# Will this change to a Trainium2 kernel pass its check?

The kernel runs 3 model parts in a row (starcoder3, gmlpb, pe) on the 8 cores of one Trainium2 chip. It is written with Tile and Bass and kept as a source tree under src/, which a build step joins into one file. The check builds it, runs it in the instruction-level simulator with the race detector on, and compares the outputs with a reference. The source before the change passes.

## The change

~~~diff
--- a/src/gmlp/enter.py
+++ b/src/gmlp/enter.py
@@ -41,7 +41,7 @@
         for j in range(3):
             c = 1536 * side + 512 * j
             i, ps = s.m["seeded"][j] if side else _seed(s, b, c, ring)
-            pe.wait(s.m["ghT"], s.m["win", b])
+            pe.wait(s.m["ghT"], s.m["win", b, side])
             for k in range(4):
                 for h in (0, 1):
                     last = pe.e.matmul(ps[64 * h : 64 * h + 64, :256], lhsT=s.ghT[:, k], rhs=s.win[b][:, k, c + 256 * h : c + 256 * h + 256], start=False, stop=k == 3)
--- a/src/gmlp/order.py
+++ b/src/gmlp/order.py
@@ -1,43 +1,43 @@
 from src.gmlp import enter, gate, plan, pos
 from src.pe import plan as eplan
 from src.star import down
-from src.star.order import fill, settle
+from src.star.order import fill
 def run(s):
     ring, big, s.down_ring = s.banks.ring(1, 2), s.banks.ring(3, 4, 0), s.banks.ring(5, 6, 7)
     x, ready = s.y0[:64, :512], list(s.m["y0", 0])
     for b in (0, 1):
         enter.norm_in(s, b, x, ready)
-        fill(s, 2)
-        if b == 0:
-            down.own(s, 0, range(4, 5), s.down_ring, s.act)
+        fill(s, 11)
         enter.turn(s, b, ring)
         enter.seed(s, b, big)
+        fill(s, 2)
         enter.project(s, b, big)
         if b == 0:
-            win0_over = (s.pe, s.pe.n)
-            plan.load_win1(s, (2,), s.m["sv"])
+            plan.load_win1(s, 1, (0, 1), [s.m["sv"], (s.pe, s.pe.n)])
+            down.own(s, 0, range(4, 5), s.down_ring, s.act)
         else:
-            eplan.load(s, ("w_o",), s.m["sv"])
-        pos.turn(s, b, ring, s.act)
-        fill(s, 4 if b else 5)
+            down.settle(s)
+            down.send(s, 1, after=s.m["sv"])
+        fill(s, 8)
+        pos.turn(s, b, ring)
+        fill(s, 8)
         gate.mix(s, b, big)
         if b == 0:
-            plan.load_win1(s, (3,), s.m["gate"])
+            plan.load_win1(s, 1, (2, 3), [s.m["gate"]])
+            plan.load_win1(s, 0, range(4), ())
             plan.load_rest1(s)
+            down.send_rows(s, 0, [s.m["gate"]])
+        else:
+            down.send(s, 2, after=s.m["gate"])
         gate.seed(s, b, big, x, ready)
-        fill(s, 3)
+        fill(s, 15)
         out = (s.gX, s.y1)[b]
         ready = gate.leave(s, b, s.banks.ring(1, 2, 3), out)
-        if b == 0:
-            settle(s)
-            down.send_rows(s, 0)
-            s.sp.wait(win0_over, (s.pe, s.pe.n))
-            eplan.load(s, ("w_k", "w_q"), None)
         x = out
-    eplan.load(s, ("w_v",), s.m["gate"])
+    eplan.load(s, ("w_up",), [s.m["gate"]])
     gate.send(s, ready)
-    settle(s)
-    eplan.load(s, ("w_up", "w_down"), s.m["all1", 0])
+    down.settle(s)
+    eplan.load(s, ("w_down",), [s.m["all1", 0]])
     eplan.load_scale(s, s.els, "ls_a", None)
     eplan.load_scale(s, s.elm, "ls_m", None)
     s.m["block1_over"] = [(s.pe, s.pe.n), (s.dve, s.dve.n), (s.act, s.act.n)]
--- a/src/gmlp/plan.py
+++ b/src/gmlp/plan.py
@@ -2,9 +2,8 @@
 from src.common.plan import region
 from src.gmlp.config import N
 def place(s):
-    f, c, a = region(s, "F"), region(s, "C", 6144), region(s, "A")
-    s.win = [f.take("win0", [128, 4, 3072]), a.take("win1", [128, 4, 3072])]
-    s.wout = [c.take("wout0", [128, 12, 512]), a.take("wout1", [128, 12, 512])]
+    s.win = [region(s, "F").take(f"win{b}", [128, 4, 3072]) for b in (0, 1)]
+    s.wout = [region(s, "C", 6144).take("wout0", [128, 12, 512]), region(s, "E", 15360).take("wout1", [128, 12, 512])]
     d = region(s, "D")
     s.wpos_raw = d.take("wpos_raw", [128, 4, 512])
     old = region(s, "G", s.xown_byte)
@@ -22,7 +21,7 @@
     s.bin_rows, s.bout_rows = [s.rows_a, s.rows_c], [s.rows_a[96:97, :512], s.rows_a[96:97, 512:]]
 def load_first(s, after):
     st, ins = s.stream, s.ins
-    s.m["win", 0] = st.slices(s.win[0], rows(ins[N + "w_in0"]), 1, after)
+    s.m["win", 0, 0] = s.m["win", 0, 1] = st.slices(s.win[0], rows(ins[N + "w_in0"]), 1, after)
     s.m["wout", 0] = st.slices(s.wout[0], rows(ins[N + "w_out0"]), 6)
 def _rows(s, out, b):
     return [s.stream.load(out[32 * i : 32 * i + 1, :], b[i * 1024 : (i + 1) * 1024].unsqueeze(0)) for i in range(3)]
@@ -36,14 +35,13 @@
     s.m["gsbs"] = []
     for b in (0, 1):
         s.m["gsbs"] += [st.load(s.gs[b], ins[N + f"g_s{b}"].partition_broadcast(128)), st.load(s.bs[b], ins[N + f"b_s{b}"].partition_broadcast(128))]
-    load_win1(s, (0, 1), None)
-def load_win1(s, ks, after):
-    s.sp.wait(after)
-    w = rows(s.ins[N + "w_in1"])
+    s.m["wout", 1] = st.slices(s.wout[1], rows(ins[N + "w_out1"]), 6)
+def load_win1(s, side, ks, after):
+    s.sp.wait(*after)
+    w, c = rows(s.ins[N + "w_in1"]), slice(1536 * side, 1536 * side + 1536)
     for k in ks:
-        s.m.setdefault(("win", 1), []).append(s.stream.load(s.win[1][:, k : k + 1], w[:, k : k + 1]))
+        s.m.setdefault(("win", 1, side), []).append(s.stream.load(s.win[1][:, k : k + 1, c], w[:, k : k + 1, c]))
 def load_rest1(s):
     s.m["bin", 1] = _rows(s, s.rows_c, s.ins[N + "b_in1"])
     s.m["wpos", 1] = s.stream.load(s.wpos_raw, rows(s.ins[N + "w_pos1"]), s.m["pos_turned", 0])
-    s.m["wout", 1] = s.stream.slices(s.wout[1], rows(s.ins[N + "w_out1"]), 6)
 
--- a/src/gmlp/pos.py
+++ b/src/gmlp/pos.py
@@ -1,8 +1,9 @@
 from src.common.banks import half
-def turn(s, b, ring, clock):
+def turn(s, b, ring):
     pe, reads = s.pe, []
     s.m["posT", b] = []
     for p in range(4):
+        clock = (s.act, s.dve)[p % 2]
         i, ps = ring.take(pe)
         pe.wait(s.m["wpos", b], s.m["ident"])
         for r in range(4):
--- a/src/pe/mlp.py
+++ b/src/pe/mlp.py
@@ -32,7 +32,7 @@
                 last = pe.e.matmul(ps, lhsT=s.ehid[:, k, t * 128 : (t + 1) * 128], rhs=s.ew["w_down"][:, k, j * 512 : (j + 1) * 512], start=k == 0, stop=k == 3)
             done = pe.mark(last)
             clock = s.dve if t % 2 else s.act
-            clock.wait(done, *s.m["down_over"])
+            clock.wait(done, *s.m["block1_over"])
             out = s.epart[:, t, j * 512 : (j + 1) * 512]
             mark = clock.mark(clock.e.copy(out, ps) if clock is s.act else clock.e.tensor_copy(out, ps))
             ring.give(b, mark)
@@ -42,7 +42,7 @@
     dve = s.dve
     bias = (s.c["ones"][96:97, :48], s.rows_c[96:97, :], s.m["ebd"])
     b, ps, mark = fold_halves(s, s.egot, range(TILES), 512, [s.m["egot", 0], s.m["egot", 1]], ring, bias)
-    dve.wait(mark, s.m["els_m"], s.m["ex2s"], *s.m["down_over"])
+    dve.wait(mark, s.m["els_m"], s.m["ex2s"])
     for j in range(2):
         js = slice(512 * j, 512 * j + 512)
         m = dve.mark(dve.e.tensor_tensor(s.y2[:, js], ps[64 * j : 64 * j + 48, :], s.elm[:, js], ALU.mult))
--- a/src/pe/order.py
+++ b/src/pe/order.py
@@ -2,30 +2,34 @@
 from src.common.kit import ACT
 from src.pe import attend, enter, mlp, out, plan, qkv
 from src.star import down
-from src.star.order import fill, settle
+from src.star.order import fill
 def run(s):
     B = s.banks.ring
+    own = lambda j, ring=s.down_ring, clock=s.act: down.own(s, j, range(5), ring, clock)
     consts.build_late(s)
     s.preload(ACT.Exp)
     qkv.tables(s, B(1, 2))
-    fill(s, 4)
+    fill(s, 31)
+    own(1)
     enter.own_columns(s, s.pid["pool"])
     plan.store_y1(s)
+    down.send(s, 3, after=s.m["all1", 0])
     enter.normalise(s, [B(i) for i in (1, 2, 3, 4)])
-    settle(s)
-    for j in (1, 2, 3, 4):
-        down.send(s, j, after=s.m["all1", 0])
+    down.send(s, 4)
+    fill(s, 5)
     big, small = B(1, 2), B(3, 4)
-    sr, tr, mr = B(6, 7), B(3, 4), B(5)
+    sr, tr, mr = B(0, 7), B(3, 4), B(1)
     k, q = qkv.block(s, "w_k", big), qkv.block(s, "w_q", big)
     qkv.evacuate(s, "w_k", k, big, small)
     v = qkv.block(s, "w_v", big)
     qkv.evacuate(s, "w_q", q, big, small)
     qkv.evacuate(s, "w_v", v, big, small)
+    s.down_ring = B(5, 6, 2)
     for u in range(9):
         if u < 6:
             attend.scores(s, u, sr)
             attend.start(s, u, sr)
+            fill(s, 3)
         if 1 <= u < 7:
             attend.finish(s, u - 1)
         if u == 1:
@@ -37,26 +41,24 @@
     attend.send(s)
     s.preload(ACT.Gelu_apprx_tanh)
     fill(s, 99)
-    s.m["down_over"] = [(s.pe, s.pe.n)]
+    down.settle(s)
     own_ring, out_ring = B(0, 5), B(1, 2)
-    own = lambda j: down.own(s, j, range(5), own_ring, s.act)
-    own(1)
+    own(2, own_ring)
+    down.send_rows(s, 1, [s.m["emixall"]])
+    down.send(s, 5)
+    own(3, own_ring)
     out.weight_sums(s, B(4))
     for t in range(3):
         out.tile(s, t, out_ring)
     out.send_stats(s)
     out.send_x2(s, B(3))
-    own(2)
-    down.send_rows(s, 1)
-    own(3)
+    own(4, own_ring)
     out.statistics(s, [B(6), B(7)])
-    down.send(s, 5, after=s.m["eh2"])
+    down.send_rows(s, 2, [s.m["eh2"]])
     mlp.up(s, B(1, 2, 3, 4))
     out.send_residual(s)
-    own(4)
-    down.send_rows(s, 2)
+    own(5, own_ring)
+    down.send_rows(s, 3)
     mlp.down(s, B(4, 5, 6, 7))
-    own(5)
-    down.send_rows(s, 3)
     mlp.own(s, B(1, 2))
 
--- a/src/pe/plan.py
+++ b/src/pe/plan.py
@@ -1,26 +1,33 @@
 from src.common import softmax
 from src.common.clock import Ring
-from src.common.kit import F32, rows
+from src.common.kit import BF, F32, rows
 from src.common.plan import region
 from src.pe.config import N, T, D, TILES
 def place(s):
-    f, a, c, b = region(s, "F"), region(s, "A"), region(s, "C", 6144), region(s, "B")
-    s.ew = {n: f.take("e" + n, [128, k, m]) for n, k, m in (("w_k", 8, 128), ("w_q", 8, 128), ("w_v", 8, 128), ("w_o", 8, 128), ("w_up", 8, 512), ("w_down", 4, D))}
+    f, a, c, d = region(s, "F"), region(s, "A"), region(s, "C", 6144), region(s, "D")
+    s.ew = {n: a.take("e" + n, [128, k, m]) for n, k, m in (("w_k", 8, 128), ("w_q", 8, 128), ("w_v", 8, 128), ("w_o", 8, 128), ("w_up", 8, 512), ("w_down", 4, D))}
     s.all1 = c.take("all1", [128, 4, 512])
     s.emixall = c.take("emixall", [128, 8, T])
     s.els = c.take("els", [128, 128])
-    s.ehT, s.eh2, s.ex2s = a.take("ehT", [128, 8, T]), a.take("eh2", [128, 8, T]), a.take("ex2s", [48, 8, 128])
-    s.eq, s.ek, s.evT = (a.take(n, [128, T]) for n in ("eq", "ek", "evT"))
-    s.ev = a.take("ev", [128, TILES, 128])
-    s.exn = Ring([a.take(f"exn{i}", [128, 512]) for i in range(3)])
-    s.epT = Ring([a.take(f"epT{i}", [128, TILES, T]) for i in range(2)])
-    s.e_soft = softmax.rings(a, "esm", T)
-    s.emix, s.ehown = a.take("emix", [128, T]), a.take("ehown", [128, T])
-    s.ex2, s.exown = a.take("ex2", [128, TILES, 128]), a.take("exown", [128, TILES, 128])
-    s.ehid = a.take("ehid", [128, 4, T])
-    s.ehn = Ring([a.take(f"ehn{i}", [128, 128]) for i in range(2)])
+    under = lambda x, name, shape, dtype=F32: region(s, "F", x).take(name, shape, dtype)
+    at = a.at_ - a.first
+    s.etmp = Ring([region(s, "A", at + 3072 * i).take(f"etmp{i}", [128, 2, T], F32) for i in range(2)])
+    s.ehT, s.eh2 = a.take("ehT", [128, 8, T]), a.take("eh2", [128, 8, T])
+    s.erows = under(f.at_ - f.first, "erows", [2, 2, T], BF)
+    s.eq, s.ek, s.evT = (f.take(n, [128, T]) for n in ("eq", "ek", "evT"))
+    s.ev = f.take("ev", [128, TILES, 128])
+    s.espread = under(f.at_ - f.first, "espread", [128, 2, T])
+    s.exn = Ring([f.take(f"exn{i}", [128, 512]) for i in range(3)])
+    s.epT = Ring([f.take(f"epT{i}", [128, TILES, T]) for i in range(2)])
+    s.e_soft = softmax.rings(f, "esm", T)
+    s.ewide = [None, under(f.at_ - f.first, "ewide1", [128, TILES, 128], BF)]
+    s.ehown, s.emix = f.take("ehown", [128, T]), f.take("emix", [128, T])
+    s.ex2, s.exown = f.take("ex2", [128, TILES, 128]), f.take("exown", [128, TILES, 128])
+    s.ehid, s.ex2s = f.take("ehid", [128, 4, T]), f.take("ex2s", [48, 8, 128])
+    s.ehn = Ring([f.take(f"ehn{i}", [128, 128]) for i in range(2)])
+    assert f.at_ - f.first <= 24 * 1024
     s.ejunk = region(s, "F", 24 * 1024 + 1792).take("ejunk", [128, 128])
-    s.epart, s.egot, s.y2 = b.take("epart", [128, TILES, D]), b.take("egot", [128, TILES, D]), b.take("y2", [48, D])
+    s.epart, s.egot, s.y2 = d.take("epart", [128, TILES, D]), d.take("egot", [128, TILES, D]), d.take("y2", [48, D])
     s.elm = region(s, "E", 28672).take("elm", [48, D])
     s.ebo = region(s, "F", 24 * 1024 + 1536).take("ebo", [1, 128])
     s.all2 = [s.nc.dram_tensor(f"all2_{h}", [T, 512], s.y2.dtype) for h in range(2)]
@@ -30,13 +37,11 @@
     s.eraw = [g.take(f"eraw{i}", [128, TILES, 32]) for i in range(2)]
     q = region(s, "G", s.xown_byte, s.xown_byte + 4096)
     r = region(s, "G", s.xown_byte + 8192, s.q_byte)
-    s.ewide = [r.take("ewide0", [128, TILES, 128]), region(s, "A", 30592).take("ewide1", [128, TILES, 128])]
+    s.ewide[0] = r.take("ewide0", [128, TILES, 128])
     s.e_rope = [Ring([x.take(f"erope_{n}{i}", [128, T]) for i in range(2)]) for n, x in zip("sab", (q, q, r))]
     s.est, s.egot_st, s.etot = q.take("est", [128, TILES, 2], F32), q.take("egot_st", [128, 8, TILES, 2], F32), q.take("etot", [128, TILES, 2], F32)
-    s.etmp = Ring([region(s, "A", 3072 * i).take(f"etmp{i}", [128, 2, T], F32) for i in range(2)])
-    s.espread = region(s, "A", 17408).take("espread", [128, 2, T], F32)
     s.egb, s.egw, s.evals = q.take("egb", [128, 8, 2]), q.take("egw", [128, 4, 2], F32), q.take("evals", [128, TILES, 2], F32)
-    s.ehilo, s.erows = q.take("ehilo", [128, TILES, 2, 2]), region(s, "A", 14336).take("erows", [2, 2, T])
+    s.ehilo = q.take("ehilo", [128, TILES, 2, 2])
     s.esmall, s.eln = q.take("esmall", [128, 3, TILES], F32), q.take("eln", [128, TILES, 8], F32)
 def load_early(s, after):
     st, ins = s.stream, s.ins
@@ -44,7 +49,7 @@
     s.m["ebo"] = st.load(s.ebo, ins[N + "b_o"].unsqueeze(0))
     s.m["ebd"] = st.load(s.rows_c[96:97, :], ins[N + "b_down"].unsqueeze(0))
 def load(s, names, after):
-    s.sp.wait(after)
+    s.sp.wait(*after)
     for n in names:
         s.m["e", n] = s.stream.slices(s.ew[n], rows(s.ins[N + n]), 8)
 def load_scale(s, out, name, after):
--- a/src/star/down.py
+++ b/src/star/down.py
@@ -2,22 +2,22 @@
 from src.common.kit import ALU, rows
 from src.common.plan import region
 from src.star.config import N, CHUNKS, TILES, D
-GROUPS = ((0, 1), (1, 2), (3, 3))
+SLOTS = 3
 ROWS = ((0, 1), (1, 2), (3, 2), (5, 1))
 def place(s):
-    s.wd = region(s, "B").take("wd", [128, 6, D])
-    e = region(s, "E")
-    one = e.take("part1", [128, TILES, 1024])
+    b = region(s, "B")
+    s.wd = [b.take(f"wd{j}", [128, 6, 512]) for j in range(6)]
     s.bd80 = region(s, "E").take("bd80", [80, D])
-    s.part = [region(s, "E", 10240).take("part0", [128, TILES, 512]), one, e.take("part2", [128, TILES, 1536])]
+    s.part = [region(s, "E", 5120 * (j % SLOTS)).take(f"part{j}", [128, TILES, 512]) for j in range(6)]
     s.got = [region(s, "G", s.xown_byte).take("got0", [128, TILES, 512])]
-    d = region(s, "D")
-    s.got += [d.take(f"got{j}", [128, TILES, 512]) for j in range(1, 6)]
+    s.got += [region(s, "B", 6144 * (j - 1)).take(f"got{j}", [128, TILES, 512]) for j in range(1, 5)]
+    s.got += [region(s, "D", 14336).take("got5", [128, TILES, 512])]
     s.y0 = region(s, "C").take("y0", [80, D])
     s.all0 = [s.nc.dram_tensor(f"all0_{r}", [640, 512 * n], s.y0.dtype) for r, (_, n) in enumerate(ROWS)]
 def load(s, after):
     s.m["bd80"] = s.stream.load(s.bd80, s.ins[N + "b_down"].partition_broadcast(80), after)
-    s.m["wd"] = s.stream.slices(s.wd, rows(s.ins[N + "w_down"]), 1)
+    w = rows(s.ins[N + "w_down"])
+    s.m["wd"] = [s.stream.load(s.wd[j], w[:, :, 512 * j : 512 * j + 512]) for j in range(6)]
 def send_residual(s):
     s.m["x2s"] = s.exchange.scatter("x2", s.x2s, s.x2, "R (S p) i f -> S (i p) R f", [s.m["x2", t] for t in range(TILES)])
     s.m["residual_sent"] = s.exchange.read
@@ -27,33 +27,35 @@
     s.m["x2b"] = s.dve.mark(s.dve.e.tensor_tensor(x, x, s.bd80, ALU.add))
 def partial(s, j, t, ring, clock):
     pe = s.pe
-    g = next(i for i, (f, n) in enumerate(GROUPS) if f <= j < f + n)
-    at = 512 * (j - GROUPS[g][0])
     c = next(i for i, (f, n) in enumerate(CHUNKS) if f <= t < f + n)
     b, ps = ring.take(pe)
-    pe.wait(s.m["hid", c])
+    pe.wait(s.m["hid", c], s.m["wd"][j])
     for k in range(6):
-        pe.wait(s.m["wd"][k])
-        last = pe.e.matmul(ps, lhsT=s.hid[:, k, t * 128 : (t + 1) * 128], rhs=s.wd[:, k, j * 512 : (j + 1) * 512], start=k == 0, stop=k == 5)
+        if k:
+            yield
+        last = pe.e.matmul(ps, lhsT=s.hid[:, k, t * 128 : (t + 1) * 128], rhs=s.wd[j][:, k], start=k == 0, stop=k == 5)
     done = pe.mark(last)
     def empty():
-        over = (s.m["mixall_read"], s.m.get("x2b"), s.m["part_sent", 0] if g == 2 else None)
+        over = (s.m["mixall_read"], s.m.get("x2b"), s.m["part_sent", j - SLOTS] if j >= SLOTS else None)
         clock.wait(done, *over)
-        out = s.part[g][:, t, at : at + 512]
+        out = s.part[j][:, t]
         mark = clock.mark(clock.e.copy(out, ps) if clock is s.act else clock.e.tensor_copy(out, ps))
         ring.give(b, mark)
-        s.m.setdefault(("partial", g), {})[j, t] = mark
-    return empty
+        s.m["partial", j, t] = mark
+    s.unsettled = empty
+    yield
+def settle(s):
+    empty, s.unsettled = s.unsettled, None
+    if empty:
+        empty()
 def send(s, j, t0=0, n=TILES, after=None):
-    g, first = next((i, f) for i, (f, w) in enumerate(GROUPS) if f <= j < f + w)
-    at = slice(512 * (j - first), 512 * (j - first) + 512)
-    marks = [m for (jj, t), m in s.m["partial", g].items() if jj == j and t0 <= t < t0 + n]
+    marks = [s.m["partial", j, t] for t in range(t0, t0 + n)]
     if (j, t0) == (0, 0):
         marks.append(s.exchange.signal("free", [s.m["residual_sent"], *s.m["h_read"]]))
     tiles = slice(t0, t0 + n)
-    mark = s.exchange.scatter(f"dn{j}_{t0}", s.got[j][:, tiles], s.part[g][:, tiles, at], "R (S p) i f -> S (R p) i f", [*marks, after])
+    mark = s.exchange.scatter(f"dn{j}_{t0}", s.got[j][:, tiles], s.part[j][:, tiles], "R (S p) i f -> S (R p) i f", [*marks, after])
     s.m.setdefault(("got", j), []).append(mark)
-    s.m.setdefault(("part_sent", g), []).append(s.exchange.read)
+    s.m.setdefault(("part_sent", j), []).append(s.exchange.read)
 def own(s, j, tiles, ring, clock):
     js, first, rows = slice(j * 512, (j + 1) * 512), 16 * tiles[0], 16 * (tiles[-1] + 1)
     res = s.x2s.rearrange("p R f -> p (R f)")[:rows, js]
@@ -64,9 +66,9 @@
     ring.give(b, done)
     s.m["folded", j] = mark
     s.m["y0", j] = [*s.m.get(("y0", j), []), done]
-def send_rows(s, r):
+def send_rows(s, r, after=()):
     f, w = ROWS[r]
     out = s.all0[r][:, :].rearrange("(i s p) f -> s i p f", s=8, p=16)
-    ready = [m for j in range(f, f + w) for m in s.m["y0", j]]
+    ready = [*(m for j in range(f, f + w) for m in s.m["y0", j]), *after]
     s.m["all0", r] = s.exchange.to_root(f"y0_{r}", lambda rank: [(out[rank], s.y0[:, f * 512 : (f + w) * 512])], ready)
 
--- a/src/star/order.py
+++ b/src/star/order.py
@@ -16,7 +16,7 @@
     fold.build(s)
     qkv.pad_weights(s)
     s.m["half"] = s.pool.mark(s.pool.e.memset(s.half, -0.5))
-    s.turn_ring = B(5, 6, 7)
+    s.turn_ring, s.unsettled = B(5, 6, 7), None
     first.stats(s, 0)
     first.sum_on_act(s, 2)
     first.normalise(s, 0)
@@ -137,27 +137,28 @@
         up.block(s, 1, m, ring)
         if m == 4:
             for t in range(2):
-                down.partial(s, 0, t, s.down_ring, (s.dve, s.act)[t % 2])()
+                _partial(s, t)
             down.send(s, 0, 0, 2)
     up_over = [(s.pe, s.pe.n), (s.act, s.act.n)]
     for t in (2, 3):
-        down.partial(s, 0, t, s.down_ring, (s.dve, s.act)[t % 2])()
+        _partial(s, t)
     down.send(s, 0, 2, 2)
     gplan.load_second(s, up_over, s.m["got", 0])
     eplan.load_early(s, up_over)
-    s.bulk = iter([(0, 4)] + [(j, t) for j in range(1, 6) for t in range(5)])
-    fill(s, 1)
-    settle(s)
-    down.send(s, 0, 4, 1)
-    fill(s, 2)
+    eplan.load(s, ("w_k", "w_q", "w_v", "w_o"), ())
+    s.bulk = _bulk(s)
+    fill(s, 11)
     down.own(s, 0, range(4), s.down_ring, s.act)
+def _partial(s, t):
+    for _ in down.partial(s, 0, t, s.down_ring, (s.dve, s.act)[t % 2]):
+        pass
+    down.settle(s)
+def _bulk(s):
+    for j, t in [(0, 4)] + [(j, t) for j in range(1, 6) for t in range(5)]:
+        down.settle(s)
+        yield from down.partial(s, j, t, s.down_ring, s.act)
 def fill(s, n):
+    down.settle(s)
     for _ in range(n):
-        j, t = next(s.bulk, (None, None))
-        settle(s)
-        if j is None:
-            return
-        s.m["unsettled"] = down.partial(s, j, t, s.down_ring, s.act)
-def settle(s):
-    s.m.pop("unsettled", lambda: None)()
+        next(s.bulk, None)
 
~~~

## Review

The change re-places win1, wout1, the pe weights, the partial slots and got1 to got5. What do the region bounds in src/common/plan.py look like?

~~~text
$ cat -n src/common/plan.py | sed -n '1,80p'
1	from src.common.arena import Region
2	from src.common.kit import KB
3	SPANS = {
4	    "G": (0, 30),
5	    "A": (30, 66),
6	    "B": (66, 102),
7	    "C": (102, 120),
8	    "D": (120, 150),
9	    "E": (150, 180),
10	    "F": (180, 206),
11	}
12	def region(s, span, first=0, last=None):
13	    a, b = SPANS[span]
14	    return Region(s.arena, a * KB + first, a * KB + last if last else b * KB)
~~~

Region spans are A 30 to 66, B 66 to 102, C 102 to 120, D 120 to 150, E 150 to 180, F 180 to 206 KB. What stands in src/star/order.py from line 81 on, with the queue order of the loads?

~~~text
$ cat -n src/star/order.py | sed -n '81,160p'
81	        qkv.rotate(s, 1, j, s.flip_ring)
82	    qkv.receive_kv(s, 1)
83	    qkv.rotate(s, 1, None, s.flip_ring)
84	    qkv.turn_v(s, (3, 4), s.flip_ring)
85	    s.attention = units
86	def _small_loads(s):
87	    raw = Count(s.tc, "tables_raw")
88	    for t, n in ((s.ga, "g_a"), (s.ba, "b_a")):
89	        raw.add(s.act.e.dma_start(out=t, in_=s.ins[N + n].rearrange("(p k) -> p k", p=128)), 16)
90	    for t, n in zip(s.raw_tables, ("cos", "sin")):
91	        s.m["tables_raw"] = raw.add(s.act.e.dma_start(out=t, in_=s.ins[N + n].rearrange("(p t) w -> p t w", p=128)), 16)
92	def _units(s):
93	    for u in range(18):
94	        if u < 15:
95	            attend.scores(s, u, s.score_ring)
96	            attend.start(s, u, s.score_ring)
97	        if u >= 3 and u % 3 == 2:
98	            attend.product(s, (u - 5) // 3, s.mix_ring)
99	            attend.send(s, (u - 5) // 3)
100	        if 1 <= u < 16:
101	            attend.finish(s, u - 1)
102	        if 2 <= u < 17:
103	            attend.turn(s, u - 2, s.flip_ring)
104	        yield
105	def back(s):
106	    B = s.banks.ring
107	    wo = B(0, 1)
108	    for _ in range(5):
109	        next(s.attention)
110	    for t in range(5):
111	        for third, _ in enumerate(out.tile(s, t, wo)):
112	            next(s.attention, None)
113	            if t in (2, 3) and third == 0:
114	                norm2.turn(s, t - 2, s.flip_ring)
115	        norm2.send_stats(s, t)
116	        if t:
117	            norm2.normalise(s, t - 1)
118	    s.preload(ACT.Gelu_apprx_tanh)
119	    s.m["mixall_read"] = [(s.pe, s.pe.n)]
120	    attention_over = [(s.pe, s.pe.n), (s.dve, s.dve.n), (s.act, s.act.n), (s.pool, s.pool.n), *s.m["mix_read"]]
121	    ring = B(2, 3, 4)
122	    up.block(s, 0, 0, ring)
123	    norm2.turn(s, 2, s.flip_ring)
124	    norm2.normalise(s, 4)
125	    up.block(s, 0, 1, ring)
126	    norm2.turn(s, 3, s.flip_ring)
127	    up.block(s, 0, 2, ring)
128	    norm2.turn(s, 4, s.flip_ring)
129	    down.send_residual(s)
130	    for m in range(3, 6):
131	        up.block(s, 0, m, ring)
132	    down.load(s, [s.m["h2", 4], *s.m["mixall_read"], *(s.m["acc", 1, j] for j in range(3)), s.m["vT", 1], s.m["kv_read", 1]])
133	    gplan.load_first(s, attention_over)
134	    down.add_bias(s)
135	    s.down_ring = B(5, 6, 7, 0)
136	    for m in range(6):
137	        up.block(s, 1, m, ring)
138	        if m == 4:
139	            for t in range(2):
140	                down.partial(s, 0, t, s.down_ring, (s.dve, s.act)[t % 2])()
141	            down.send(s, 0, 0, 2)
142	    up_over = [(s.pe, s.pe.n), (s.act, s.act.n)]
143	    for t in (2, 3):
144	        down.partial(s, 0, t, s.down_ring, (s.dve, s.act)[t % 2])()
145	    down.send(s, 0, 2, 2)
146	    gplan.load_second(s, up_over, s.m["got", 0])
147	    eplan.load_early(s, up_over)
148	    s.bulk = iter([(0, 4)] + [(j, t) for j in range(1, 6) for t in range(5)])
149	    fill(s, 1)
150	    settle(s)
151	    down.send(s, 0, 4, 1)
152	    fill(s, 2)
153	    down.own(s, 0, range(4), s.down_ring, s.act)
154	def fill(s, n):
155	    for _ in range(n):
156	        j, t = next(s.bulk, (None, None))
157	        settle(s)
158	        if j is None:
159	            return
160	        s.m["unsettled"] = down.partial(s, j, t, s.down_ring, s.act)
~~~

src/star/order.py line 142 sets up_over from pe and act after the up blocks. The old back() sends tile 4 of got0 at line 151; how does down.own read got0, and which marks does it wait for?

~~~text
$ cat -n src/star/down.py | sed -n '1,75p'
1	from src.common.fold import fold
2	from src.common.kit import ALU, rows
3	from src.common.plan import region
4	from src.star.config import N, CHUNKS, TILES, D
5	GROUPS = ((0, 1), (1, 2), (3, 3))
6	ROWS = ((0, 1), (1, 2), (3, 2), (5, 1))
7	def place(s):
8	    s.wd = region(s, "B").take("wd", [128, 6, D])
9	    e = region(s, "E")
10	    one = e.take("part1", [128, TILES, 1024])
11	    s.bd80 = region(s, "E").take("bd80", [80, D])
12	    s.part = [region(s, "E", 10240).take("part0", [128, TILES, 512]), one, e.take("part2", [128, TILES, 1536])]
13	    s.got = [region(s, "G", s.xown_byte).take("got0", [128, TILES, 512])]
14	    d = region(s, "D")
15	    s.got += [d.take(f"got{j}", [128, TILES, 512]) for j in range(1, 6)]
16	    s.y0 = region(s, "C").take("y0", [80, D])
17	    s.all0 = [s.nc.dram_tensor(f"all0_{r}", [640, 512 * n], s.y0.dtype) for r, (_, n) in enumerate(ROWS)]
18	def load(s, after):
19	    s.m["bd80"] = s.stream.load(s.bd80, s.ins[N + "b_down"].partition_broadcast(80), after)
20	    s.m["wd"] = s.stream.slices(s.wd, rows(s.ins[N + "w_down"]), 1)
21	def send_residual(s):
22	    s.m["x2s"] = s.exchange.scatter("x2", s.x2s, s.x2, "R (S p) i f -> S (i p) R f", [s.m["x2", t] for t in range(TILES)])
23	    s.m["residual_sent"] = s.exchange.read
24	def add_bias(s):
25	    x = s.x2s.rearrange("p R f -> p (R f)")
26	    s.dve.wait(s.m["x2s"], s.m["bd80"])
27	    s.m["x2b"] = s.dve.mark(s.dve.e.tensor_tensor(x, x, s.bd80, ALU.add))
28	def partial(s, j, t, ring, clock):
29	    pe = s.pe
30	    g = next(i for i, (f, n) in enumerate(GROUPS) if f <= j < f + n)
31	    at = 512 * (j - GROUPS[g][0])
32	    c = next(i for i, (f, n) in enumerate(CHUNKS) if f <= t < f + n)
33	    b, ps = ring.take(pe)
34	    pe.wait(s.m["hid", c])
35	    for k in range(6):
36	        pe.wait(s.m["wd"][k])
37	        last = pe.e.matmul(ps, lhsT=s.hid[:, k, t * 128 : (t + 1) * 128], rhs=s.wd[:, k, j * 512 : (j + 1) * 512], start=k == 0, stop=k == 5)
38	    done = pe.mark(last)
39	    def empty():
40	        over = (s.m["mixall_read"], s.m.get("x2b"), s.m["part_sent", 0] if g == 2 else None)
41	        clock.wait(done, *over)
42	        out = s.part[g][:, t, at : at + 512]
43	        mark = clock.mark(clock.e.copy(out, ps) if clock is s.act else clock.e.tensor_copy(out, ps))
44	        ring.give(b, mark)
45	        s.m.setdefault(("partial", g), {})[j, t] = mark
46	    return empty
47	def send(s, j, t0=0, n=TILES, after=None):
48	    g, first = next((i, f) for i, (f, w) in enumerate(GROUPS) if f <= j < f + w)
49	    at = slice(512 * (j - first), 512 * (j - first) + 512)
50	    marks = [m for (jj, t), m in s.m["partial", g].items() if jj == j and t0 <= t < t0 + n]
51	    if (j, t0) == (0, 0):
52	        marks.append(s.exchange.signal("free", [s.m["residual_sent"], *s.m["h_read"]]))
53	    tiles = slice(t0, t0 + n)
54	    mark = s.exchange.scatter(f"dn{j}_{t0}", s.got[j][:, tiles], s.part[g][:, tiles, at], "R (S p) i f -> S (R p) i f", [*marks, after])
55	    s.m.setdefault(("got", j), []).append(mark)
56	    s.m.setdefault(("part_sent", g), []).append(s.exchange.read)
57	def own(s, j, tiles, ring, clock):
58	    js, first, rows = slice(j * 512, (j + 1) * 512), 16 * tiles[0], 16 * (tiles[-1] + 1)
59	    res = s.x2s.rearrange("p R f -> p (R f)")[:rows, js]
60	    b, ps, mark = fold(s, s.got[j], tiles, rows, s.m["got", j], ring, res, s.m["x2b"])
61	    clock.wait(mark)
62	    out, src = s.y0[first:rows, js], ps[first:]
63	    done = clock.mark(clock.e.copy(out, src) if clock is s.act else clock.e.tensor_copy(out, src))
64	    ring.give(b, done)
65	    s.m["folded", j] = mark
66	    s.m["y0", j] = [*s.m.get(("y0", j), []), done]
67	def send_rows(s, r):
68	    f, w = ROWS[r]
69	    out = s.all0[r][:, :].rearrange("(i s p) f -> s i p f", s=8, p=16)
70	    ready = [m for j in range(f, f + w) for m in s.m["y0", j]]
71	    s.m["all0", r] = s.exchange.to_root(f"y0_{r}", lambda rank: [(out[rank], s.y0[:, f * 512 : (f + w) * 512])], ready)
~~~

down.own lists the marks of s.m["got", j] for its fold (line 60), and these come from down.send alone in that file. The shown lines give two places that send got0, lines 141 and 145 (tiles 0 to 3), plus line 151 which the change deletes; no send of tile 4 stands in the new gmlp/order.py or pe/order.py. Which down.send lines exist over src/?

~~~text
$ grep -rnE 'down\.send\(|\.scatter\(|def scatter|def signal|def to_root|xown_byte|q_byte|unsettled' src
src/pe/mlp.py:40:        s.m["egot", j] = s.exchange.scatter(f"edn{j}", s.egot[:, :, j * 512 : (j + 1) * 512], s.epart[:, :, j * 512 : (j + 1) * 512], "R (S p) i f -> S (R p) i f", marks)
src/pe/order.py:17:        down.send(s, j, after=s.m["all1", 0])
src/pe/order.py:53:    down.send(s, 5, after=s.m["eh2"])
src/pe/plan.py:31:    q = region(s, "G", s.xown_byte, s.xown_byte + 4096)
src/pe/plan.py:32:    r = region(s, "G", s.xown_byte + 8192, s.q_byte)
src/pe/out.py:27:    s.m["ex2s"] = s.exchange.scatter("ex2", s.ex2s, s.ex2, "R (S p) i f -> S (i p) R f", [s.m["ex2", t] for t in range(TILES)])
src/schedule.py:43:    s.q_byte = g.at_ - g.first
src/common/exchange.py:22:    def signal(self, name, after=()):
src/common/exchange.py:31:    def scatter(self, name, out, in_, pattern, after=(), **sizes):
src/common/exchange.py:33:    def to_root(self, name, parts_of, after=()):
src/gmlp/gate.py:30:    s.m["gate"] = s.exchange.scatter(f"gate{b}", s.gate, s.mixed, "R (S p) i f -> S (i p) R f", marks)
src/gmlp/plan.py:10:    old = region(s, "G", s.xown_byte)
src/gmlp/enter.py:65:    s.m["sv"] = s.exchange.scatter(f"sv{b}", s.sv, v, "R (i p) (S f) -> S (R p) i f", [done], p=16)
src/star/down.py:13:    s.got = [region(s, "G", s.xown_byte).take("got0", [128, TILES, 512])]
src/star/down.py:22:    s.m["x2s"] = s.exchange.scatter("x2", s.x2s, s.x2, "R (S p) i f -> S (i p) R f", [s.m["x2", t] for t in range(TILES)])
src/star/down.py:54:    mark = s.exchange.scatter(f"dn{j}_{t0}", s.got[j][:, tiles], s.part[g][:, tiles, at], "R (S p) i f -> S (R p) i f", [*marks, after])
src/star/order.py:141:            down.send(s, 0, 0, 2)
src/star/order.py:145:    down.send(s, 0, 2, 2)
src/star/order.py:151:    down.send(s, 0, 4, 1)
src/star/order.py:160:        s.m["unsettled"] = down.partial(s, j, t, s.down_ring, s.act)
src/star/order.py:162:    s.m.pop("unsettled", lambda: None)()
src/star/up.py:7:    q = region(s, "G", s.q_byte)
src/star/out.py:8:    s.xown_byte = g.at_ - g.first
~~~

The complete list shows lines 141, 145 and 151 of src/star/order.py as the sends of got0, and the change deletes 151. Which tiles of got does the fold helper in src/common/fold.py read, and does it wait on anything besides the marks it is given?

~~~text
$ cat -n src/common/fold.py | sed -n '1,50p'
1	from src.common.kit import ALU
2	MIDDLE = 64
3	def build(s):
4	    pool, comb = s.pool, s.comb
5	    mark = pool.mark(pool.e.memset(comb, 0.0))
6	    t = comb[:, MIDDLE : MIDDLE + 16]
7	    for r in range(8):
8	        pool.wait(mark)
9	        mark = pool.mark(pool.e.affine_select(out=t, in_=t, compare_op=ALU.not_equal, fill=1.0, base=-16 * r, pattern=[[-1, 16]], channel_multiplier=1))
10	    s.m["comb"] = mark
11	def window(s, i, rows):
12	    return s.comb[:, MIDDLE - 16 * i : MIDDLE - 16 * i + rows]
13	def fold(s, got, tiles, rows, arrived, ring, residual, ready):
14	    pe, n = s.pe, got.shape[2]
15	    b, ps = ring.take(pe)
16	    o = ps[:rows, :n]
17	    pe.wait(ready, s.m["comb"])
18	    pe.e.matmul(o, lhsT=s.c["ident"][:rows, :rows], rhs=residual, start=True, stop=False)
19	    pe.wait(arrived)
20	    for i in tiles:
21	        last = pe.e.matmul(o, lhsT=window(s, i, rows), rhs=got[:, i], start=False, stop=i == tiles[-1])
22	    return b, o, pe.mark(last)
23	def fold_halves(s, got, tiles, n, arrived, ring, bias):
24	    pe, rows = s.pe, 16 * len(tiles)
25	    ones, row, ready = bias
26	    b, ps = ring.take(pe)
27	    pe.wait(ready)
28	    for h in range(2):
29	        pe.e.matmul(ps[64 * h : 64 * h + rows, :n], lhsT=ones[:, :rows], rhs=row[:, h * n : (h + 1) * n], start=True, stop=False)
30	    pe.wait(*arrived)
31	    for i in tiles:
32	        for h in range(2):
33	            o = ps[64 * h : 64 * h + rows, :n]
34	            last = pe.e.matmul(o, lhsT=window(s, i, rows), rhs=got[:, i, h * n : (h + 1) * n], start=False, stop=i == tiles[-1])
35	    return b, ps, pe.mark(last)
~~~

fold line 17 waits for ready (x2b from own) and the comb mark, line 19 for the marks given as arrived; lines 20 and 21 then read got[:, i] for each of the given tiles. How do the libraries track unwritten SBUF bytes and bytes that belong to another tensor?

~~~text
$ grep -rnE 'uninit|unwritten|not written|never written|stale|other tensor|another tensor|valid_bytes|poison|uninitialized' lib/concourse
(library or docs, not printed)
~~~

Which gmlp tensors lie over got0 in region G, and what else do src/gmlp/plan.py lines 1 to 55 place or load?

~~~text
$ cat -n src/gmlp/plan.py | sed -n '1,55p'
1	from src.common.kit import F32, rows
2	from src.common.plan import region
3	from src.gmlp.config import N
4	def place(s):
5	    f, c, a = region(s, "F"), region(s, "C", 6144), region(s, "A")
6	    s.win = [f.take("win0", [128, 4, 3072]), a.take("win1", [128, 4, 3072])]
7	    s.wout = [c.take("wout0", [128, 12, 512]), a.take("wout1", [128, 12, 512])]
8	    d = region(s, "D")
9	    s.wpos_raw = d.take("wpos_raw", [128, 4, 512])
10	    old = region(s, "G", s.xown_byte)
11	    s.posT = [old.take(f"posT{b}", [128, 4, 512]) for b in (0, 1)]
12	    s.gX = d.take("gX", [64, 512])
13	    s.gxn, s.ghT = d.take("gxn", [64, 512]), d.take("ghT", [128, 4, 64])
14	    s.uv = d.take("uv", [128, 1536])
15	    s.sv, s.mixed = d.take("sv", [128, 4, 192]), d.take("mixed", [128, 4, 192])
16	    s.gate, s.gpT = d.take("gate", [64, 8, 192]), d.take("gpT", [128, 12, 64])
17	    s.gs = [d.take(f"gs{b}", [128, 192]) for b in (0, 1)]
18	    s.bs = [d.take(f"bs{b}", [128, 192]) for b in (0, 1)]
19	    s.rows_a, s.rows_c = d.take("rows_a", [128, 1024]), region(s, "D", 28672).take("rows_c", [128, 1024])
20	    s.y1 = region(s, "D", 27648).take("y1", [64, 512])
21	    s.gsm = d.take("gsm", [128, 48], F32)
22	    s.bin_rows, s.bout_rows = [s.rows_a, s.rows_c], [s.rows_a[96:97, :512], s.rows_a[96:97, 512:]]
23	def load_first(s, after):
24	    st, ins = s.stream, s.ins
25	    s.m["win", 0] = st.slices(s.win[0], rows(ins[N + "w_in0"]), 1, after)
26	    s.m["wout", 0] = st.slices(s.wout[0], rows(ins[N + "w_out0"]), 6)
27	def _rows(s, out, b):
28	    return [s.stream.load(out[32 * i : 32 * i + 1, :], b[i * 1024 : (i + 1) * 1024].unsqueeze(0)) for i in range(3)]
29	def load_second(s, up_over, quiet):
30	    st, ins = s.stream, s.ins
31	    s.sp.wait(*up_over)
32	    s.m["bin", 0] = _rows(s, s.rows_a, ins[N + "b_in0"])
33	    s.sp.wait(*quiet)
34	    s.m["wpos", 0] = st.load(s.wpos_raw, rows(ins[N + "w_pos0"]))
35	    s.m["bout"] = [st.load(s.bout_rows[b], ins[N + f"b_out{b}"].unsqueeze(0)) for b in (0, 1)]
36	    s.m["gsbs"] = []
37	    for b in (0, 1):
38	        s.m["gsbs"] += [st.load(s.gs[b], ins[N + f"g_s{b}"].partition_broadcast(128)), st.load(s.bs[b], ins[N + f"b_s{b}"].partition_broadcast(128))]
39	    load_win1(s, (0, 1), None)
40	def load_win1(s, ks, after):
41	    s.sp.wait(after)
42	    w = rows(s.ins[N + "w_in1"])
43	    for k in ks:
44	        s.m.setdefault(("win", 1), []).append(s.stream.load(s.win[1][:, k : k + 1], w[:, k : k + 1]))
45	def load_rest1(s):
46	    s.m["bin", 1] = _rows(s, s.rows_c, s.ins[N + "b_in1"])
47	    s.m["wpos", 1] = s.stream.load(s.wpos_raw, rows(s.ins[N + "w_pos1"]), s.m["pos_turned", 0])
48	    s.m["wout", 1] = s.stream.slices(s.wout[1], rows(s.ins[N + "w_out1"]), 6)
~~~

Which bytes of G does src/star/out.py take at xown_byte, and what writes them?

~~~text
$ cat -n src/star/out.py | sed -n '1,50p'
1	from concourse import bass
2	from src.common.kit import ALU, ACT, rows
3	from src.common.plan import region
4	from src.star.config import N, TILES
5	def place(s):
6	    c, g = region(s, "C"), s.g
7	    s.wo = c.take("wo", [128, 24, 384])
8	    s.xown_byte = g.at_ - g.first
9	    s.xown = g.take("xown", [128, TILES, 384])
10	    s.x2 = g.take("x2", [128, TILES, 384])
11	    tail = region(s, "F", 24 * 1024)
12	    s.bo = tail.take("bo", [1, 384])
13	    s.junk = tail.take("junk", [128, 384])
14	def load(s):
15	    pid = s.pid["sp"] = s.nc.sync.partition_id()
16	    st, x = s.stream, s.ins[N + "x"].rearrange("(t p) n -> p t n", p=128)
17	    s.m["xown"] = st.load(s.xown, x[:, :, bass.ds(pid * 384, 384)])
18	    s.m["bo"] = st.load(s.bo, s.ins[N + "b_o"].unsqueeze(0))
19	    s.m["wo"] = st.slices(s.wo, rows(s.ins[N + "w_o"]), 12)
20	def tile(s, t, ring):
21	    pe, dve, act = s.pe, s.dve, s.act
22	    b, ps = ring.take(pe)
23	    pe.wait(s.m["bo"], s.m["ones"])
24	    pe.e.matmul(ps[:, :384], lhsT=s.c["ones"][:1, :], rhs=s.bo, start=True, stop=False)
25	    pe.wait(s.m["mixall", t])
26	    for k in range(24):
27	        pe.wait(s.m["wo"][k])
28	        last = pe.e.matmul(ps[:, :384], lhsT=s.mixall[t][:, k // 3, k % 3], rhs=s.wo[:, k], start=False, stop=k == 23)
29	        if k % 8 == 7 and k < 23:
30	            yield
31	    done = pe.mark(last)
32	    st = s.norm_st[:, t]
33	    dve.wait(done, s.m["xown"])
34	    x2 = dve.mark(dve.e.scalar_tensor_tensor(s.x2[:, t], ps[:, :384], 1.0, s.xown[:, t], ALU.mult, ALU.add, accum_out=st[:, 0:1]))
35	    ring.give(b, x2)
36	    act.wait(x2, s.m.get(("x2", t - 1)))
37	    s.m["x2", t] = act.mark(act.e.activation(s.junk, s.x2[:, t], ACT.Square, accum_out=st[:, 1:2]))
38	    yield
~~~

out.py lines 8 to 10 put xown and x2 at xown_byte, 3840 bytes each, so tile 4 of got0 at bytes 4096 to 5120 lies in x2, written at line 34. Does the interpreter stub say that reads of another tensor's bytes are refused?

~~~text
$ grep -rnE '[Uu]ninit|lifetime|overlapp|alias|last wrote|wrote (it|them)|NaN|stale|earlier tensor|previous (owner|tensor)|owner|another' lib/concourse/bass_interp_rust.pyi
(library or docs, not printed)
~~~

The stub line 462 says that unwritten bytes, or another tensor's, raise by default. Does the stub around line 453 state precisely which reads the uninitialised-read check refuses?

~~~text
$ cat -n lib/concourse/bass_interp_rust.pyi | sed -n '445,475p'
(library or docs, not printed)
~~~

By stub lines 461 to 463, with the check on such reads left on as by default, a read that finds bytes last written through another tensor raises. In src/star/up.py, which bytes and waits fix that A is free at up_over?

~~~text
$ grep -rnE 'wu|take|hid|def rings' src/star/up.py
6:    s.wu = region(s, "A").take("wu", [128, 24, 768])
8:    s.hid = q.take("hid", [128, 6, T])
10:    s.m["wu"] = s.stream.slices(s.wu, rows(s.ins[N + "w_up"]), 4)
15:    b, ps = ring.take(pe)
18:        pe.wait(s.m["wu"][k])
19:        last = pe.e.matmul(ps[:, :w], lhsT=s.wu[:, k, m * 128 : (m + 1) * 128], rhs=s.h2[:, f : f + n, k // 3, k % 3], start=k == 0, stop=k == 23)
22:    s.m["hid", c] = act.mark(act.e.activation(s.hid[:, m, t0 : t0 + w], ps[:, :w], ACT.Gelu_apprx_tanh, bias=col(s, N + "b_up", m), scale=1.0))
23:    ring.give(b, s.m["hid", c])
~~~

How large are the rings of softmax.rings in src/common/softmax.py, given the new bound of 24 KB asserted in src/pe/plan.py?

~~~text
$ cat -n src/common/softmax.py | sed -n '1,30p'
1	from src.common.banks import half
2	from src.common.clock import Ring
3	from src.common.kit import F32, ALU, ACT, AX
4	class Rings:
5	    def __init__(self, region, name, width):
6	        self.e = Ring([region.take(f"{name}_e{i}", [128, width]) for i in range(3)])
7	        self.p = Ring([region.take(f"{name}_p{i}", [128, width]) for i in range(3)])
8	        self.c = Ring([region.take(f"{name}_c{i}", [128, 8], F32) for i in range(4)])
9	def rings(region, name, width):
10	    return Rings(region, name, width)
11	def start(s, b, ps, n, scored, ring, r):
12	    dve, act = s.dve, s.act
13	    ci, c = r.c.take(dve)
14	    dve.wait(scored)
15	    m = dve.mark(dve.e.tensor_reduce(c[:, 0:1], ps[:, :n], AX.X, ALU.max, negate=True))
16	    ei, e = r.e.take(act)
17	    act.wait(m)
18	    ex = act.mark(act.e.activation(e[:, :n], ps[:, :n], ACT.Exp, bias=c[:, 0:1], scale=1.0, accum_out=c[:, 1:2]))
19	    ring.give(b, ex)
20	    return ci, c, ei, e, n, ex
21	def finish(s, started, r):
22	    ci, c, ei, e, n, ex = started
23	    dve = s.dve
24	    dve.wait(ex)
25	    inv = dve.mark(dve.e.reciprocal(c[:, 2:3], c[:, 1:2]))
26	    pi, p = r.p.take(dve)
27	    dve.wait(inv)
28	    done = dve.mark(dve.e.tensor_scalar(p[:, :n], e[:, :n], c[:, 2:3], None, ALU.mult))
29	    r.e.give(ei, done)
30	    r.c.give(ci, done)
~~~

softmax.py gives e_soft 6 x 768 + 4 x 32 = 4736 bytes, which with the other 19456 bytes of new F tensors is 24192, below the asserted 24576.

## Verdict

1. The old back() sent tile 4 of got0 (star/order.py line 151). The change deletes that line; the down.send list over src/ and the change's added lines show no replacement. Sends at 141 and 145 cover tiles 0 to 3.
2. down.own(0, range(4, 5)) remains. fold waits for the marks in s.m["got", 0], now two and both reached, so its wait on them does not deadlock, and its matmul reads got0[:, 4].
3. got0 starts at xown_byte, so tile 4 is bytes 4096 to 5120. xown takes 3840 bytes and x2 the next 3840 (star/out.py 9 and 10); DVE wrote these bytes as x2 (line 34). posT1 follows only in block 1.
4. PE's read is ordered after that DVE write by the x2b wait, so no race; by the interpreter stub (lines 461 to 463) a read of another tensor's bytes raises while that check is on, its default.
5. Placement closes: A needs 24576 + 12288 = 36864 bytes, exactly its span; F needs 24192 of 24576. The w_k to w_o loads follow load_second's up_over wait; wu was read before. wout1 in E follows the same wait, after the mixall reads.
6. Later cross-core reuse of B by got3 and got4 was not fully closed, but comes after the bad read.

Forecast: bad read.

## The check

~~~text
tile_stack_starcoder3_gmlpb_pe.py: 39 modules, 1804 lines
E   concourse.bass_interp.WorkerFailure: Worker process crashed during simulation: 1 (exit code 1), 2 (exit code 1), 3 (exit code 1), 4 (exit code 1), 5 (exit code 1), 6 (exit code 1), 7 (exit code 1), 8 (exit code 1)
E   Worker 1 raised RuntimeError: Attempt to read data for sbuf tensor timed_kernel/got0_207 (id: 116) accessed memory that's potentially conflicting with
E     - timed_kernel/x2_130 (debug: Some(OpDebugInfo(OpDebugInfoData { op_name: None, tensorizer_id: None, filename: Some("tile_stack_starcoder3_gmlpb_pe.py"), lineno: Some(51), bass_funcname: Some("common_arena__Arena.at"), kernel_name: Some("test_tile_stack_starcoder3_gmlpb_pe:timed_kernel"), 
E    [len(self.mem_ids) = 214]
E   caused by RuntimeError: in instruction I-16800: OpDebugInfo(OpDebugInfoData { op_name: None, tensorizer_id: None, filename: Some("tile_stack_starcoder3_gmlpb_pe.py"), lineno: Some(324), bass_funcname: Some("common_fold__fold"), kernel_name: Some("test_tile_stack_starcoder3_gmlpb_pe:timed_kernel"), 
E   (The other workers' errors are in this exception's `raised`, and on stderr.)
1 failed
~~~

## Finding the cause

The run confirmed a bad read: got0 read in fold found bytes of x2, as the deleted send implies. With fill(s, 11), the seventh step settles partial (0, 4), so its mark exists before down.own for tiles 0 to 3. Does restoring the send there let the whole check pass?

Every worker crashed, and worker 1's message names got0 read over bytes of x2 in fold. The change replaced fill(s, 1), settle(s), down.send(s, 0, 4, 1), fill(s, 2) in back() of src/star/order.py with fill(s, 11) and dropped the send. The remaining got0 sends, (0, 0, 2) and (0, 2, 2), fill tiles 0 to 3. In block 0 gmlp/order.py calls down.own(s, 0, range(4, 5), ...), whose fold waits for the two existing marks and reads got0[:, 4]. That slice is bytes 4096 to 5120 from xown_byte; x2 occupies 3840 to 7680 and wrote them last. The partial (0, 4) was computed, but never left part0.

~~~diff
--- a/src/star/order.py
+++ b/src/star/order.py
@@ -148,6 +148,7 @@
     eplan.load(s, ("w_k", "w_q", "w_v", "w_o"), ())
     s.bulk = _bulk(s)
     fill(s, 11)
+    down.send(s, 0, 4, 1)
     down.own(s, 0, range(4), s.down_ring, s.act)
 def _partial(s, t):
     for _ in down.partial(s, 0, t, s.down_ring, (s.dve, s.act)[t % 2]):
~~~

The check likely passes. Partial (0, 4) ends on step 6 and is settled on step 7 of fill(s, 11), so the send finds its mark; it delivers got0 tile 4 before both own calls, and part3's part_sent wait for slot 0 then covers all three sends.

~~~text
tile_stack_starcoder3_gmlpb_pe.py: 39 modules, 1805 lines
Relative error of output 0 in the simulator: 5.228e-03
Relative error of output 1 in the simulator: 7.930e-03
Relative error of output 2 in the simulator: 8.590e-03
1 passed
~~~

## Why

In back() of src/star/order.py the change replaced the short fills around down.send(s, 0, 4, 1) with fill(s, 11) and dropped that send. Partial (0, 4) was still computed into part0, but the remaining sends of got0 carried tiles 0 to 3. down.own for tile 4 stayed in src/gmlp/order.py; its fold waits for the marks listed in s.m["got", 0], which down.send appends, so no mark stood for the missing tile. The changed kernel failed on a read of got0 in fold, in conflict with x2, which lies over tile 4's bytes. Restoring the send before the first own call, the patch's one edit, made the check pass. In these runs, got0 held where its three sends together covered tiles 0 to 4, and failed where the tile 4 send was missing though own still read that tile.

Read before the verdict: src/common/plan.py:1-80, src/star/order.py:81-160, src/star/down.py:1-75, src/common/fold.py:1-50, src/gmlp/plan.py:1-55, src/star/out.py:1-50, lib/concourse/bass_interp_rust.pyi:445-475, src/common/softmax.py:1-30.
